# Will this change to a Trainium2 kernel pass its check?

The kernel runs 3 model parts in a row (persimmon, moonl, qwen317) on the 8 cores of one Trainium2 chip. It is written with Tile and Bass and kept as a source tree under src/, which a build step joins into one file. The check builds it, runs it in the instruction-level simulator with the race detector on, and compares the outputs with a reference. The source before the change passes.

## The change

~~~diff
--- a/src/common/places.py
+++ b/src/common/places.py
@@ -44,14 +44,15 @@
     "m_qT": (2, A + 10), "m_rot": (1.5, A + 12), "m_t1": (3, A + 13.5), "m_t2": (3, W + 121.5), "m_rotT": (1, W + 124.5),
     "m_qL": (5.75, A + 32), "m_p": (1.25, A + 56, A + 57.25, A + 58.5), "m_pT": (2, A + 18, A + 20), "m_mixL": (5.75, A + 24),
     "m_mixT": (2, A + 30), "m_one": (1 / 32, *(A + 55 + i / 32 for i in range(16))), "m_sq": (1, A + 38),
-    "m_x3": (6, A + 32), "m_h3": (2, A), "m_sqT": (2, A + 2), "m_x3_hi": (2, A + 4), "m_x3_lo": (2, A + 6), "m_root": (0.5, A + 8), "m_h3_all": (7.5, W + 88.5, W + 91, W + 96),
+    "m_x3": (6, A + 32), "m_h3": (2, A), "m_sqT": (2, A + 2), "m_x3_hi": (2, A + 4), "m_x3_lo": (2, A + 6), "m_root": (0.5, A + 8), "m_h3_all": (3.75, *(W + 88.5 + 3.75 * b for b in range(4))), "m_root_all": (2.5, W + 125.5),
+    "m_root_halves": (0.3125, A + 9.03125), "m_root_col": (1 / 32, A + 15.25),
     "m_hid": (5, A + 44), "m_hid_last": (0.125, A + 15), "m_th": (1.25, A + 10, A + 11.25), "m_gate": (1.25, A + 12.5, A + 13.75),
     "m_part": (3, W + 103.5, W + 88.5, A + 55, A + 58, W + 91.5), "m_arrived": (3, A, A + 3, A + 6, A + 16, A + 19), "m_y1": (3, W + 116),
 }
 QWEN = {
     "k_past": (4, A + 10, W + 106.5, W + 84, W + 110.5), "v_past": (16, W),
     "q_kT": (8, W + 16, A + 24), "q_w_qkv": (16, W + 60), "q_w_o": (8, W + 76),
-    "q_x_own": (0.75, A + 9.25), "q_mine": (1 / 32, A + 9), "q_xT_own": (0.375, W + 119), "q_xT": _const(4000, 3072), "q_yT": (0.375, W + 119.5),
+    "q_x_own": (0.75, A + 9.25), "q_mine": (1 / 32, A + 9), "q_over": (0.0625, A + 15.3125, A + 15.375), "q_eps_rows": (0.5, A + 13.9375), "q_eps": (1 / 32, A + 15.28125), "q_xT_own": (0.375, W + 119), "q_xT": _const(4000, 3072), "q_yT": (0.375, W + 119.5),
     "q_sqT": (3, W + 121), "q_h": (1, W + 31), "q_halves": (1, W + 32), "q_part": (1, W + 35), "q_arrived": (4, A + 39), "q_y2": (1, W + 44), "q_one": (0.125, W + 45),
     "q_qk": (1, W + 45.125), "q_u": (1, W + 46.125), "q_t": (1, W + 28), "q_sq2": (1, W + 29), "q_qkv": (0.75, W + 30),
     "q_qm": (1, A + 10), "q_p": (1, A + 11), "q_pT": (1, A + 12), "q_dot": (0.5, A + 13), "q_fresh": (0.0625, A + 13.5),
--- a/src/moonl/down.py
+++ b/src/moonl/down.py
@@ -42,6 +42,6 @@
     def add():
         for a, y in enumerate(ys):
             cols = slice(512 * a, 512 * a + 512)
-            ctx.nc.vector.tensor_tensor(plan.y[lo:hi, cols], y[lo:hi, :], plan.x3[lo:hi, cols], ALU.add)
+            ctx.nc.vector.scalar_tensor_tensor(plan.y[lo:hi, cols], y[lo:hi, :], plan.root_col[lo:hi, :], plan.x3[lo:hi, cols], ALU.mult, ALU.add)
     return add
 
--- a/src/moonl/oproj.py
+++ b/src/moonl/oproj.py
@@ -1,8 +1,7 @@
 from src.common import norms
-from src.common.exchange import gather_chunks
-from src.common.types import ACT, ALU, BF, ENGINES, F32, P
+from src.common.exchange import Exchange
+from src.common.types import ACT, ALU, BF, CORES, ENGINES, F32, P
 from src.moonl import config as c
-CHUNKS = (2, 4, 6)
 STEP = 3
 def blocks(ctx, plan, b):
     nc, n, y = ctx.nc, c.MY_TOKENS, ctx.mem.bank("m_x3T", [P, STEP, c.MY_TOKENS], F32, 4 + b)
@@ -17,33 +16,35 @@
     nc, n, count = ctx.nc, c.MY_TOKENS, c.KT // STEP
     own, sq = ctx.tile("m_h3", [P, c.KT, n], BF), ctx.tile("m_sqT", [P, c.KT, n], BF)
     plan.x3_hi, plan.x3_lo = ctx.tile("m_x3_hi", [P, c.KT, n], BF), ctx.tile("m_x3_lo", [P, c.KT, n], BF)
-    total, root = ctx.mem.bank("m_ss", [P, n], F32, 1), ctx.tile("m_root", [P, n], F32)
-    gain = lambda m: ctx.const.col("moonl_g_m", m)
+    total, plan.root = ctx.mem.bank("m_ss", [P, n], F32, 1), ctx.tile("m_root", [P, n], F32)
+    chunks = [ctx.tile("m_h3_all", [P, CORES, STEP * n], BF) for _ in range(count)]
+    plan.root_all = ctx.tile("m_root_all", [P, CORES, n], F32)
     def add_squares(b):
         for m in range(STEP * b, STEP * b + STEP):
             nc.tensor.matmul(total[:], ctx.const.ones[:], sq[:, m, :], start=m == 0, stop=m == c.KT - 1)
-    def halve(b, y):
-        part = slice(STEP * b, STEP * b + STEP)
-        nc.vector.tensor_copy(plan.x3_hi[:, part, :], y[:])
-        nc.vector.tensor_tensor(plan.x3_lo[:, part, :], y[:], plan.x3_hi[:, part, :], ALU.subtract)
-    with ctx.tc.manual_schedule(engines=ENGINES):
-        for b in range(count):
-            y = blocks(ctx, plan, b)
-            nc.scalar.activation(sq[:, STEP * b : STEP * b + STEP, :], y[:], ACT.Square)
+    with Exchange(ctx, [tile[:] for tile in [*chunks, plan.root_all]], "m_norm") as ex, ctx.tc.manual_schedule(engines=ENGINES):
+        for b, chunk in enumerate(chunks):
+            y, part = blocks(ctx, plan, b), slice(STEP * b, STEP * b + STEP)
+            for a in range(STEP):
+                nc.scalar.mul(own[:, STEP * b + a, :], y[:, a, :], ctx.const.col("moonl_g_m", STEP * b + a))
+            nc.scalar.activation(sq[:, part, :], y[:], ACT.Square)
+            ex.gather(chunk[:], own[:, part, :].rearrange("p k t -> p (k t)"))
             if b:
                 add_squares(b - 1)
-            if b < count - 1:
-                for a in range(STEP):
-                    nc.scalar.mul(own[:, STEP * b + a, :], y[:, a, :], gain(STEP * b + a))
-                halve(b, y)
+            nc.vector.tensor_copy(plan.x3_hi[:, part, :], y[:])
+            nc.vector.tensor_tensor(plan.x3_lo[:, part, :], y[:], plan.x3_hi[:, part, :], ALU.subtract)
         add_squares(count - 1)
-        norms.inverse_root(ctx, root[:], total[:], c.EPS, 1.0 / c.WIDTH)
-        for lo, hi in ((0, 2), (2, 6), (6, c.KT - STEP)):
-            nc.vector.tensor_tensor(own[:, lo:hi, :], own[:, lo:hi, :], root[:].unsqueeze(1).broadcast_to([P, hi - lo, n]), ALU.mult)
-        for a in range(STEP):
-            nc.vector.scalar_tensor_tensor(own[:, c.KT - STEP + a, :], y[:, a, :], gain(c.KT - STEP + a), root[:], ALU.mult, ALU.mult)
-        halve(count - 1, y)
-        plan.hg, plan.hg_arrived = gather_chunks(ctx, "m_norm", "m_h3_all", own[:].rearrange("p k t -> p (k t)"), n, CHUNKS)
+        norms.inverse_root(ctx, plan.root[:], total[:], c.EPS, 1.0 / c.WIDTH)
+        plan.hg = [(STEP * b, STEP * b + STEP, chunk) for b, chunk in enumerate(chunks)]
+        plan.hg_arrived = ex.gather(plan.root_all[:], plan.root[:])
+def root_column(ctx, plan):
+    nc, n, turned = ctx.nc, c.MY_TOKENS, ctx.mem.bank("m_root", [c.MY_TOKENS, 1], F32, 1)
+    halves, plan.root_col = ctx.tile("m_root_halves", [1, 2, n], BF), ctx.tile("m_root_col", [n, 1], F32)
+    nc.vector.tensor_copy(halves[:, 0, :], plan.root[0:1, :])
+    nc.vector.tensor_tensor(halves[:, 1, :], plan.root[0:1, :], halves[:, 0, :], ALU.subtract)
+    for k in range(2):
+        nc.tensor.matmul(turned[:], halves[:, k, :], ctx.const.ones[0:1, 0:1], start=k == 0, stop=k == 1)
+    nc.vector.tensor_copy(plan.root_col[:], turned[:])
 class Residual:
     def __init__(self, ctx, plan):
         self.ctx, self.plan, n = ctx, plan, c.MY_TOKENS
--- a/src/moonl/up.py
+++ b/src/moonl/up.py
@@ -32,16 +32,17 @@
                 if residual and lo == 0:
                     residual = residual.add(s)
         s.finish([plan.w_gu, *(h for _, _, h in plan.hg)], "full")
-        s.finish([plan.hid, *banks, *ths, *gates], "dve")
+        s.finish([plan.hid, plan.root_all, *banks, *ths, *gates], "dve")
         s.finish([plan.hid_last], "last")
 def _finish(ctx, plan, s, m, half, part, y, full, ths, gates):
     nc, pair = ctx.nc, s.count["dve"]
     th, gate = ths[pair % SLOTS], gates[pair % SLOTS]
     if part == 0:
-        s.wait("act", "full", full)
+        s.wait("dve", "full", full)
+        s.wait("act", "mid", s.add("mid", nc.vector.tensor_tensor(gate[:], y[:], plan.root_all[:, 4 * half : 4 * half + 4, :], ALU.mult)))
         s.wait("act", "dve", pair - SLOTS + 1)
-        s.wait("dve", "act", s.add("act", nc.scalar.activation(th[:], y[:], ACT.Tanh, scale=0.5)))
-        s.add("mid", nc.vector.scalar_tensor_tensor(gate[:], th[:], 1.0, y[:], ALU.add, ALU.mult))
+        s.wait("dve", "act", s.add("act", nc.scalar.activation(th[:], gate[:], ACT.Tanh, scale=0.5)))
+        s.add("mid", nc.vector.scalar_tensor_tensor(gate[:], th[:], 1.0, gate[:], ALU.add, ALU.mult))
         return
     out = plan.hid[:, m, :, 4 * half : 4 * half + 4, :].rearrange("p i r j -> p r i j")
     g4, u4 = (t.rearrange("p r (i j) -> p r i j", j=OWN) for t in (gate[:], y[:]))
--- a/src/qwen317/take.py
+++ b/src/qwen317/take.py
@@ -4,13 +4,16 @@
 from src.qwen317 import config as c
 OWN = slice(64, 80)
 BLOCKS = c.BEFORE // 128
-def prepare(ctx, plan, hi, lo):
+def prepare(ctx, plan, hi, lo, root):
     nc, mine = ctx.nc, ctx.mem.bank("q_mine", [P, 1], F32, 1)
     nc.tensor.matmul(mine[:], ctx.const.ones[OWN, :], plan.source[OWN, 16:17], start=True, stop=True)
     factor, plan.residual = ctx.tile("q_mine", [P, 1], F32), ctx.tile("q_x_own", [P, BLOCKS, c.BATCH], F32)
     nc.vector.tensor_copy(factor[:], mine[:])
     nc.vector.tensor_tensor(plan.residual[:], hi[:, :, OWN], lo[:, :, OWN], ALU.add)
-    nc.vector.tensor_scalar_mul(plan.residual[:], plan.residual[:], factor[:])
+    over = ctx.tile("q_over", [P, c.BATCH], F32)
+    nc.vector.reciprocal(over[:], root[:, OWN])
+    nc.vector.scalar_tensor_tensor(plan.residual[:], plan.residual[:], factor[:], over[:].unsqueeze(1).broadcast_to([P, BLOCKS, c.BATCH]),
+                                   ALU.mult, ALU.mult)
 def part(ctx, plan, hid, w_down):
     nc = ctx.nc
     ps, count = Banks(ctx, "q_part", [1]).next([P, BLOCKS, c.BATCH], F32), hid.shape[1]
@@ -37,12 +40,25 @@
     nc.vector.tensor_copy(y[:], ps[:])
     nc.scalar.activation(plan.squares[:].rearrange("p k (r b) -> p k r b", b=c.BATCH),
                          y[:].unsqueeze(2).broadcast_to([P, BLOCKS, times, c.BATCH]), ACT.Square)
+def epsilon(ctx, plan, root_all):
+    nc, over, times = ctx.nc, ctx.tile("q_over", [P, c.BATCH], F32), c.ROWS // c.BATCH
+    rows, column = ctx.tile("q_eps_rows", [1, 2, c.ROWS], BF), ctx.mem.bank("q_eps", [c.ROWS, 1], F32, 1)
+    plan.eps = ctx.tile("q_eps", [c.ROWS, 1], F32)
+    nc.vector.tensor_tensor(over[:], root_all[:, c.SOURCE, OWN], root_all[:, c.SOURCE, OWN], ALU.mult)
+    nc.vector.reciprocal(over[:], over[:])
+    by_row = lambda tile: tile.rearrange("p (r b) -> p r b", b=c.BATCH)
+    wide = over[0:1, :].unsqueeze(1).broadcast_to([1, times, c.BATCH])
+    nc.vector.tensor_copy(by_row(rows[:, 0, :]), wide)
+    nc.vector.tensor_tensor(by_row(rows[:, 1, :]), wide, by_row(rows[:, 0, :]), ALU.subtract)
+    for k in range(2):
+        nc.tensor.matmul(column[:], rows[:, k, :], ctx.const.ones[0:1, 0:1], start=k == 0, stop=k == 1)
+    nc.vector.tensor_scalar_mul(plan.eps[:], column[:], c.EPS)
 def norm(ctx, plan):
     nc, sums = ctx.nc, Banks(ctx, "q_ss", [1]).next([c.ROWS, 1], F32)
     one = plan.one = ctx.tile("q_one", [c.ROWS, 32], F32)
     for k in range(c.KT):
         nc.tensor.matmul(sums[:], plan.squares[:, k % BLOCKS, :], ctx.const.ones[:, 0:1], start=k == 0, stop=k == c.KT - 1)
-    nc.scalar.activation(one[:, 2:3], sums[:], ACT.Ln, bias=ctx.const.eps[c.EPS][:], scale=1.0 / c.WIDTH)
+    nc.scalar.activation(one[:, 2:3], sums[:], ACT.Ln, bias=plan.eps[:], scale=1.0 / c.WIDTH)
     nc.scalar.activation(one[:, 0:1], one[:, 2:3], ACT.Exp, scale=-0.5)
     nc.scalar.activation(one[:, 1:2], one[:, 2:3], ACT.Exp, scale=-1.0)
 
--- a/src/schedule.py
+++ b/src/schedule.py
@@ -86,7 +86,8 @@
     for quarter in range(4):
         q_loads.turn_keys(ctx, after, quarter, keys[quarter], ring)
     ctx.stage()
-    take.prepare(ctx, after, plan.x3_hi, plan.x3_lo)
+    m_oproj.root_column(ctx, plan)
+    take.prepare(ctx, after, plan.x3_hi, plan.x3_lo, plan.root)
     out.prepare(ctx, after)
     ctx.stage()
     ctx.stream.hold(plan.hg_arrived)
@@ -107,6 +108,7 @@
         q_loads.output(ctx, plan)
         output.store(1, plan.arrived)
         m_down.tile(ctx, before, 0)
+        take.epsilon(ctx, plan, before.root_all)
         m_down.tile(ctx, before, 1)
         take.total(ctx, plan)
         ps = q_heads.project(ctx, plan)
~~~

## Review

The diff multiplies y by plan.root_col inside add() of src/moonl/down.py, while y and plan.y rows are sliced lo:hi. This look, from that hunk, asks which rows lo:hi covers, and which engines and waits stand around add().

~~~text
$ cat -n src/moonl/down.py | sed -n '1,48p'
1	from src.common import order, sums
2	from src.common.arena import Banks
3	from src.common.exchange import Exchange
4	from src.common.pipeline import Pipeline
5	from src.common.types import ALU, BF, F32, OWN, P
6	from src.moonl import config as c
7	def begin(ctx, plan):
8	    plan.arrived = {i: ctx.tile("m_arrived", [P, c.WIDTH], BF) for i in range(c.TILES)}
9	    plan.y, plan.parts = ctx.tile("m_y1", [c.MY_TOKENS, c.WIDTH], BF), {}
10	    plan.pipe, plan.ring, plan.sums = Pipeline(ctx, "m_down"), Banks(ctx, "m_down", (0, 2, 3)), Banks(ctx, "m_sum", [6, 7, 1])
11	def tile(ctx, plan, i, engines=("act", "dve")):
12	    nc, part = ctx.nc, ctx.tile("m_part", [P, c.WIDTH], BF)
13	    banks = [plan.ring.next([P, 512], F32) for _ in range(c.WIDTH // 512)]
14	    with plan.pipe.section() as s:
15	        for a, y in enumerate(banks):
16	            cols = slice(512 * a, 512 * a + 512)
17	            for k in range(c.HT):
18	                last = nc.tensor.matmul(y[:], plan.hid[:, k, i].rearrange("p r j -> p (r j)"), plan.w_down[:, k, cols],
19	                                        start=k == 0, stop=k == c.HT - 1)
20	            engine = engines[(a + i) % len(engines)]
21	            s.wait(engine, "full", s.add("full", last))
22	            s.add(engine, nc.scalar.mul(part[:, cols], y[:], 0.5) if engine == "act" else nc.vector.tensor_scalar_mul(part[:, cols], y[:], 0.5))
23	            s.finish([y], engine)
24	        s.finish([plan.hid, plan.w_down], "full")
25	        s.finish([part], "act", "dve")
26	    plan.parts[i] = part
27	class Sends:
28	    def __init__(self, ctx, plan):
29	        self.ctx, self.plan = ctx, plan
30	    def first(self, tiles, behind):
31	        with Exchange(self.ctx, [tile[:] for tile in self.plan.arrived.values()], "m_down") as self.exchange:
32	            for i in tiles:
33	                self.tile(i)
34	                order.behind(self.ctx, self.exchange.trigger, behind, "the decode layer's rows go first")
35	    def tile(self, i):
36	        self.exchange.scatter(self.plan.arrived[i][:], self.plan.parts[i][:], "R (S j) f -> S (R j) f", j=OWN)
37	def collect(ctx, plan, tiles):
38	    n, lo, hi = c.MY_TOKENS, 32 * (OWN * min(tiles) // 32), OWN * (max(tiles) + 1)
39	    ys = [plan.sums.next([n, 512], F32) for _ in range(c.WIDTH // 512)]
40	    for a, y in enumerate(ys):
41	        sums.groups(ctx, y, lambda i: plan.arrived[i][:, 512 * a : 512 * a + 512], tiles, False)
42	    def add():
43	        for a, y in enumerate(ys):
44	            cols = slice(512 * a, 512 * a + 512)
45	            ctx.nc.vector.tensor_tensor(plan.y[lo:hi, cols], y[lo:hi, :], plan.x3[lo:hi, cols], ALU.add)
46	    return add
~~~

lo is a multiple of 32 by line 38 and hi is OWN*(max+1); Banks hands tile() its PSUM from banks 0, 2, 3 and collect() from 6, 7, 1, and no wait is written around add(). Banks comes from src/common/arena.py by line 2: how are banks and named tiles placed there?

~~~text
$ cat -n src/common/arena.py | sed -n '1,75p'
1	from contextlib import ExitStack
2	from src.common.places import PLACES, SBUF_KB
3	KB = 1024
4	BANK = 2 * KB
5	SIZE = {"bfloat16": 2, "float32": 4}
6	class Arena:
7	    def __init__(self, tc):
8	        self.stack, self.count, self.turns = ExitStack(), 0, {}
9	        self.sb = self.stack.enter_context(tc.sbuf_pool(name="arena", bufs=1))
10	        self.ps = self.stack.enter_context(tc.psum_pool(name="banks", bufs=1))
11	    def _tag(self, name):
12	        self.count += 1
13	        return f"{name}_{self.count}"
14	    def tile(self, name, shape, dtype):
15	        size, *slots = PLACES[name]
16	        turn = self.turns[name] = self.turns.get(name, -1) + 1
17	        offset, need = int(slots[turn % len(slots)] * KB), SIZE[dtype.name]
18	        for n in shape[1:]:
19	            need *= n
20	        assert need <= size * KB and offset + need <= SBUF_KB * KB and offset % 32 == 0, (name, need, size, offset)
21	        return self.sb.tile(shape, dtype, name=name, tag=self._tag(name), offset=offset)
22	    def bank(self, name, shape, dtype, bank):
23	        return self.ps.tile(shape, dtype, name=name, tag=self._tag(name), offset=bank * BANK)
24	    def close(self):
25	        self.stack.close()
26	class Banks:
27	    def __init__(self, ctx, name, banks):
28	        self.mem, self.name, self.banks, self.turn = ctx.mem, name, list(banks), 0
29	    def next(self, shape, dtype):
30	        bank = self.banks[self.turn % len(self.banks)]
31	        self.turn += 1
32	        return self.mem.bank(self.name, shape, dtype, bank)
~~~

The earlier lines left open where root_column, prepare and epsilon stand among the other calls. This look, from the schedule hunks of the diff, asks in which order the stages of src/schedule.py run and which calls precede and follow the three new calls.

~~~text
$ cat -n src/schedule.py | sed -n '58,137p'
58	        m_loads.o(ctx, plan, a - 1)
59	    if a == 1:
60	        m_loads.turn_lift(ctx, plan)
61	        q_loads.tables(ctx, later)
62	def moonl_begins(ctx, before, plan, a):
63	    plan.y0 = before.y
64	    if a < latent.CHUNKS:
65	        latent.squares(ctx, plan, a)
66	    if a == latent.CHUNKS - 1:
67	        latent.norm(ctx, plan)
68	def moonl(ctx, plan, after, finish_before):
69	    latent.turn_own(ctx, plan)
70	    latent.project(ctx, plan)
71	    with ctx.tc.manual_schedule(engines={mybir.EngineType.PE}):
72	        query.run(ctx, plan, lambda: latent.turn_all(ctx, plan))
73	        finish_before()
74	    output = exchange.Publish(ctx, "0", 0, plan.y0, [(0, p.TILES)])
75	    output.send()
76	    ctx.stream.hold(plan.lat_arrived)
77	    keys = [q_loads.keys(ctx, quarter) for quarter in range(4)]
78	    m_loads.o(ctx, plan, 2)
79	    m_loads.gate_up(ctx, plan)
80	    m_attention.run(ctx, plan)
81	    m_attention.lift(ctx, plan)
82	    ctx.stage()
83	    m_oproj.run(ctx, plan)
84	    ctx.stage()
85	    ring = Banks(ctx, "kT", [2, 3, 4, 5])
86	    for quarter in range(4):
87	        q_loads.turn_keys(ctx, after, quarter, keys[quarter], ring)
88	    ctx.stage()
89	    take.prepare(ctx, after, plan.x3_hi, plan.x3_lo)
90	    out.prepare(ctx, after)
91	    ctx.stage()
92	    ctx.stream.hold(plan.hg_arrived)
93	    m_loads.down(ctx, plan)
94	    q_loads.weights(ctx, after)
95	    q_loads.values(ctx, after)
96	    output.store(0)
97	    m_up.run(ctx, plan)
98	    ctx.stage()
99	    return output
100	def moonl_ends_and_qwen(ctx, before, plan, output):
101	    ctx.const.log_and_exp(ctx)
102	    m_down.begin(ctx, before)
103	    sends = m_down.Sends(ctx, before)
104	    with ctx.tc.manual_schedule(engines=ENGINES):
105	        take.part(ctx, plan, before.hid_last, before.w_down)
106	        ctx.stream.hold(plan.arrived)
107	        q_loads.output(ctx, plan)
108	        output.store(1, plan.arrived)
109	        m_down.tile(ctx, before, 0)
110	        m_down.tile(ctx, before, 1)
111	        take.total(ctx, plan)
112	        ps = q_heads.project(ctx, plan)
113	        take.norm(ctx, plan)
114	        q_heads.norm_and_turn(ctx, plan, ps)
115	        sends.first((0, 1), ctx.trigger)
116	        m_down.tile(ctx, before, 4)
117	        sends.tile(4)
118	        q_attention.queries(ctx, plan)
119	        m_down.collect(ctx, before, (0, 1))()
120	        exchange.publish(ctx, "1_a", 1, before.y, [(0, 2)])
121	        ctx.stage()
122	        m_down.tile(ctx, before, 2, ("act",))
123	        sends.tile(2)
124	        s = q_attention.scores(ctx, plan)
125	        q_attention.softmax(ctx, plan, s)
126	        m_down.tile(ctx, before, 3, ("act",))
127	        sends.tile(3)
128	        add = m_down.collect(ctx, before, (4,))
129	        q_attention.mix(ctx, plan)
130	        add()
131	        out.begin(ctx, plan, before.y)
132	        out.send(ctx, plan, before.y)
133	        m_down.collect(ctx, before, (2, 3))()
134	        warm.pe(ctx, 4, before.w_down[:, 0, :512], 2)
135	        out.store(ctx, plan)
136	        exchange.publish(ctx, "1_b", 1, before.y, [(2, 4)], direct=True)
137	def run(ctx):
~~~

src/common/arena.py showed that tiles take the next place in PLACES, in turn, from pools with explicit offsets, and that tile() checks size, bounds and an offset that is a multiple of 32 bytes. The schedule hunks of the diff put root_column before prepare, and epsilon between tile 0 and tile 1. From the diff's places hunk: which other tiles lie over the new offsets of m_h3_all, m_root_all, m_root_halves, m_root_col and the q_ tiles?

~~~text
$ cat -n src/common/places.py | sed -n '1,76p'
1	SBUF_KB = 207.5
2	W, A = 16.5, 145.0
3	def _const(byte, size):
4	    return (size / 1024, byte / 1024)
5	CONST = {
6	    "ident": _const(0, 256), "mask": _const(256, 256), "ones": _const(512, 256), "pick": _const(768, 32),
7	    "first_rows": _const(8096, 4096),
8	    "vec": _const(800, 480), "eps": (32 / 1024, 1280 / 1024, 1312 / 1024), "own16": _const(1344, 32), "own": _const(1376, 192),
9	    "source": _const(9248, 96), "vec_rows": _const(1632, 256), "vec_raw": _const(1888, 32), "vec_down": _const(1920, 64), "pick_i": _const(2848, 1152),
10	    "stats": (160 / 1024, *((2144 + 160 * i) / 1024 for i in range(4))),
11	    "rows": _const(4000, 4096),
12	    "b_up_row": _const(4000, 2048), "gb": _const(6048, 1024), "products": (0.5, 7072 / 1024, 7584 / 1024), "kind": _const(1984, 128), "rank": _const(2112, 32),
13	    "b_up_kinds": _const(16800, 64), "root_kinds": _const(16864, 32),
14	    "x_own": _const(8096, 4096),
15	    "q_raw": _const(8096, 1024), "q_raw_row": _const(9472, 1024), "own_row": _const(9120, 64), "head": _const(9184, 32), "head_block": _const(9216, 32),
16	    "table": _const(12192, 3072), "swing": _const(15264, 1536),
17	    "m_turn_k": _const(12192, 512), "m_turn_q": _const(12704, 512), "m_cs": _const(13216, 256),
18	    "spread": _const(7840, 256), "q_table": _const(13472, 2048), "of_batch": _const(15520, 1024),
19	}
20	PERSIMMON = {
21	    "w_qk_in": (4, *(W + 24 + 4 * n for n in range(4))), "w_v_in": (4, W + 40, W + 44), "w_qkv": (24, W),
22	    "w_o": (16, *(W + 24 + 16 * a for a in range(4))),
23	    "w_up": (16, *(W + 88.5 + 16 * m for m in range(2))),
24	    "w_down": (8, W, W + 8, W + 16, W + 120.5),
25	    "h": (24, A), "b_qkv": (1.5, A + 59.5), "bias": (1.5, W + 124.5), "moments": (1 / 32, 1568 / 1024, 1600 / 1024, 2784 / 1024, 2816 / 1024), "b_col": (1, A + 57),
26	    "x_half": (2, W + 88.5, W + 90.5), "x": (4, *(W + 92.5 + 4 * i for i in range(5))), "n1": (4, *(W + 112.5 + 4 * i for i in range(3))),
27	    "qT": (6, A + 24), "kT": (3, A + 30), "v": (3, A + 33), "sq": (2, A + 36), "qn": (2, A + 38, A + 40), "turned": (1, A + 42, A + 43),
28	    "tmp": (2, A + 44), "p": (1.5, A + 47, A + 48.5, A + 50), "pT": (1.5, A + 51.5, A + 53, A + 54.5),
29	    "one": (1 / 32, *(A + 56 + i / 32 for i in range(15))), "mix_out": (3, A + 56.5), "mix_in": (3, A + 59.5),
30	    "cs": (0.375, A + 46), "gain_swap": (0.125, A + 46.375), "gains": (0.25, A + 46.5), "gain_row": (0.25, A + 46.75),
31	    "shift": (1 / 32, A + 56.5 - 1 / 32), "minus_mean": (0.21875, A + 46.6875), "unit": (0.1875, A + 46.5),
32	    "sq2": (3, A + 51), "x1_hi": (3, A + 56.5), "x1_lo": (3, A + 32), "mean2": (0.375, A + 45), "root2": (0.375, A + 45.375),
33	    "rank_values": (0.375, A + 45.75), "rank_rounded": (0.1875, A + 46.125), "rank_all": (1.5, A + 36), "root_col": (1 / 32, A + 55.75, A + 55.75 + 1 / 32),
34	    "x1": (8, A + 24), "h2": (3.1875, A + 24), "h2_all": (6, A, A + 6, A + 12, A + 18),
35	    "hid": (12, A + 39), "relu": (1.5, A + 51, A + 52.5, A + 54), "y0": (4, A + 51),
36	    "part": (6, A + 56, A + 32), "arrived": (6, *(A + 6 * a for a in range(4))),
37	}
38	MOONL = {
39	    "m_w_q": (54, W + 24), "m_w_kv": (10.5, W + 78),
40	    "m_w_lift": (18, W + 88.5), "m_w_kT": (9, W + 106.5),
41	    "m_w_o": (12, W, W + 12, A + 39),
42	    "m_w_gu": (24, W + 24), "m_w_down": (12, W + 48),
43	    "m_n1": (3, W + 115.5), "m_h": (2, W + 118.5), "m_lat_own": (1, W + 120.5), "m_lat": (5, A), "m_latT": (5, A + 5),
44	    "m_qT": (2, A + 10), "m_rot": (1.5, A + 12), "m_t1": (3, A + 13.5), "m_t2": (3, W + 121.5), "m_rotT": (1, W + 124.5),
45	    "m_qL": (5.75, A + 32), "m_p": (1.25, A + 56, A + 57.25, A + 58.5), "m_pT": (2, A + 18, A + 20), "m_mixL": (5.75, A + 24),
46	    "m_mixT": (2, A + 30), "m_one": (1 / 32, *(A + 55 + i / 32 for i in range(16))), "m_sq": (1, A + 38),
47	    "m_x3": (6, A + 32), "m_h3": (2, A), "m_sqT": (2, A + 2), "m_x3_hi": (2, A + 4), "m_x3_lo": (2, A + 6), "m_root": (0.5, A + 8), "m_h3_all": (7.5, W + 88.5, W + 91, W + 96),
48	    "m_hid": (5, A + 44), "m_hid_last": (0.125, A + 15), "m_th": (1.25, A + 10, A + 11.25), "m_gate": (1.25, A + 12.5, A + 13.75),
49	    "m_part": (3, W + 103.5, W + 88.5, A + 55, A + 58, W + 91.5), "m_arrived": (3, A, A + 3, A + 6, A + 16, A + 19), "m_y1": (3, W + 116),
50	}
51	QWEN = {
52	    "k_past": (4, A + 10, W + 106.5, W + 84, W + 110.5), "v_past": (16, W),
53	    "q_kT": (8, W + 16, A + 24), "q_w_qkv": (16, W + 60), "q_w_o": (8, W + 76),
54	    "q_x_own": (0.75, A + 9.25), "q_mine": (1 / 32, A + 9), "q_xT_own": (0.375, W + 119), "q_xT": _const(4000, 3072), "q_yT": (0.375, W + 119.5),
55	    "q_sqT": (3, W + 121), "q_h": (1, W + 31), "q_halves": (1, W + 32), "q_part": (1, W + 35), "q_arrived": (4, A + 39), "q_y2": (1, W + 44), "q_one": (0.125, W + 45),
56	    "q_qk": (1, W + 45.125), "q_u": (1, W + 46.125), "q_t": (1, W + 28), "q_sq2": (1, W + 29), "q_qkv": (0.75, W + 30),
57	    "q_qm": (1, A + 10), "q_p": (1, A + 11), "q_pT": (1, A + 12), "q_dot": (0.5, A + 13), "q_fresh": (0.0625, A + 13.5),
58	    "q_mix": (0.1875, A + 13.625),
59	}
60	PLACES = CONST | PERSIMMON | MOONL | QWEN
~~~

A hazard named here: m_root_all must be awaited in the up stage, which lists it in a finish call of the diff. This look, from the up.py hunk, asks which waits bind the matmuls and the vector engine, and how part 1 uses y and gate.

~~~text
$ cat -n src/moonl/up.py | sed -n '1,60p'
1	from src.common.arena import Banks
2	from src.common.pipeline import Pipeline
3	from src.common.types import ACT, ALU, BF, CORES, F32, OWN, P
4	from src.moonl import config as c
5	from src.moonl import oproj
6	RING, SLOTS = 6, 2
7	def run(ctx, plan):
8	    nc, n = ctx.nc, c.MY_TOKENS
9	    plan.hid = ctx.tile("m_hid", [P, c.HT, c.TILES, CORES, OWN], BF)
10	    plan.hid_last = ctx.tile("m_hid_last", [P, c.HT, OWN], BF)
11	    ring = Banks(ctx, "m_gu", range(2, 2 + RING))
12	    banks = [ring.next([P, 4, n], F32) for _ in range(RING)]
13	    ths, gates = ([ctx.tile(name, [P, 4, n], F32) for _ in range(SLOTS)] for name in ("m_th", "m_gate"))
14	    pairs, residual = [(m, half) for m in range(c.HT) for half in range(2)], oproj.Residual(ctx, plan)
15	    with Pipeline(ctx, "m_up", ("full", "act", "mid", "dve", "last")).section() as s:
16	        for group in (pairs[: RING // 2], *([pair] for pair in pairs[RING // 2 :])):
17	            ys = {}
18	            for m, half in group:
19	                at = pairs.index((m, half))
20	                s.wait("tensor", "dve", at - RING // 2 + 1)
21	                for part in range(2):
22	                    ys[m, half, part] = banks[(2 * at + part) % RING]
23	            for lo, hi, h in plan.hg:
24	                h4 = h[:].rearrange("p r (k t) -> p r k t", t=n)
25	                for (m, half, part), y in ys.items():
26	                    for k in range(lo, hi):
27	                        last = nc.tensor.matmul(y[:], plan.w_gu[:, part, k, 128 * m : 128 * m + 128], h4[:, 4 * half : 4 * half + 4, k - lo, :],
28	                                                start=k == 0, stop=k == c.KT - 1)
29	                    if hi == c.KT:
30	                        full = s.add("full", last)
31	                        _finish(ctx, plan, s, m, half, part, y, full, ths, gates)
32	                if residual and lo == 0:
33	                    residual = residual.add(s)
34	        s.finish([plan.w_gu, *(h for _, _, h in plan.hg)], "full")
35	        s.finish([plan.hid, *banks, *ths, *gates], "dve")
36	        s.finish([plan.hid_last], "last")
37	def _finish(ctx, plan, s, m, half, part, y, full, ths, gates):
38	    nc, pair = ctx.nc, s.count["dve"]
39	    th, gate = ths[pair % SLOTS], gates[pair % SLOTS]
40	    if part == 0:
41	        s.wait("act", "full", full)
42	        s.wait("act", "dve", pair - SLOTS + 1)
43	        s.wait("dve", "act", s.add("act", nc.scalar.activation(th[:], y[:], ACT.Tanh, scale=0.5)))
44	        s.add("mid", nc.vector.scalar_tensor_tensor(gate[:], th[:], 1.0, y[:], ALU.add, ALU.mult))
45	        return
46	    out = plan.hid[:, m, :, 4 * half : 4 * half + 4, :].rearrange("p i r j -> p r i j")
47	    g4, u4 = (t.rearrange("p r (i j) -> p r i j", j=OWN) for t in (gate[:], y[:]))
48	    s.wait("dve", "full", full)
49	    s.wait("dve", "mid", s.count["mid"])
50	    if half:
51	        s.add("last", nc.vector.tensor_tensor(plan.hid_last[:, m, :], g4[:, 3, c.TILES - 1], u4[:, 3, c.TILES - 1], ALU.mult))
52	    for a in range(4):
53	        last = nc.vector.tensor_tensor(out[:, a], g4[:, a], u4[:, a], ALU.mult)
54	    s.add("dve", last)
~~~

Hazard: Exchange now opens before the projection in oproj.py and sends five gathers inside a manual schedule. This look, from the Exchange name in the diff, asks which semaphores and counts a gather uses, and what the return value of gather is.

~~~text
$ cat -n src/common/exchange.py | sed -n '1,80p'
1	from concourse import mybir
2	from concourse.replica_groups import get_cc_xor_peer_info
3	from src.common import order
4	from src.common.types import BF, CORES, GROUP, OWN, P
5	class Exchange:
6	    def __init__(self, ctx, outs, stream):
7	        self.ctx = ctx
8	        self.block = ctx.tc.collective(replica_groups=GROUP, shared_outs=outs, sems=len(outs), stream=stream)
9	    def __enter__(self):
10	        self.handle, self.sent = self.block.__enter__(), 0
11	        return self
12	    def __exit__(self, *error):
13	        return self.block.__exit__(*error)
14	    def _send(self, out, in_, **pattern):
15	        cc, sem = self.handle, self.handle.sems[self.sent]
16	        self.sent += 1
17	        inc = cc.remote_dma_broadcast_einops(out, in_, remote_sem=sem, **pattern)
18	        self.trigger = cc.last_trigger
19	        return cc.wait_inc(sem, inc, acquire=[out])
20	    def gather(self, out, in_, pattern="R p f -> S p R f", **sizes):
21	        return self._send(out, in_, repeat=pattern, sizes=sizes or None)
22	    def scatter(self, out, in_, pattern="R p S f -> S p R f", **sizes):
23	        return self._send(out, in_, rearrange=pattern, sizes=sizes or None)
24	def gather(ctx, stream, out, in_, pattern="R p f -> S p R f", **sizes):
25	    with Exchange(ctx, [out], stream) as ex:
26	        wait = ex.gather(out, in_, pattern, **sizes)
27	    ctx.trigger = ex.trigger
28	    return wait
29	def scatter(ctx, stream, out, in_, pattern="R p S f -> S p R f", **sizes):
30	    with Exchange(ctx, [out], stream) as ex:
31	        wait = ex.scatter(out, in_, pattern, **sizes)
32	    ctx.trigger = ex.trigger
33	    return wait
34	def gather_chunks(ctx, stream, place, own, n, counts):
35	    cuts = [sum(counts[:k]) for k in range(len(counts) + 1)]
36	    chunks = [(lo, hi, ctx.tile(place, [P, CORES, (hi - lo) * n], BF)) for lo, hi in zip(cuts, cuts[1:])]
37	    with Exchange(ctx, [tile[:] for _, _, tile in chunks], stream) as ex:
38	        for lo, hi, tile in chunks:
39	            last = ex.gather(tile[:], own[:, lo * n : hi * n])
40	    return chunks, last
41	def to_rank0(ctx, stream, pieces, wholes, own=lambda: None, then=lambda: None, engines=(mybir.EngineType.Pool, mybir.EngineType.SP)):
42	    tc = ctx.tc
43	    with tc.collective(replica_groups=GROUP, shared_outs=wholes, sems=1, stream=stream) as cc:
44	        (got,) = cc.sems
45	        for arm in tc.SwitchCoreId(list(engines), n=128):
46	            rank = arm.logical % CORES
47	            if rank:
48	                peer = get_cc_xor_peer_info(arm.logical, rank)
49	                for slot, mine in pieces:
50	                    cc.remote_dma(slot(rank), mine, remote_sem=got, pid=peer.peer_pid, routing_id=peer.peer_routing_id,
51	                                  dma_engine_mask=peer.peer_dma_mask)
52	            else:
53	                total = sum(bin(get_cc_xor_peer_info(arm.logical + r, r).peer_dma_mask).count("1") for r in range(1, CORES))
54	                cc.wait_entry_barrier(synchronizes=wholes)
55	                own()
56	                cc.wait_inc(got, total * len(pieces), acquire=wholes)
57	                then()
58	class Publish:
59	    def __init__(self, ctx, name, n, y, blocks, direct=False):
60	        self.ctx, self.name, at, half = ctx, name, 0, y.shape[-1] // 2
61	        whole = ctx.nc.dram_tensor(f"whole_{name}", [sum(hi - lo for lo, hi in blocks), CORES, OWN, y.shape[-1]], BF)
62	        self.pieces, self.own, self.stores = [], [], []
63	        for lo, hi in blocks:
64	            part, mine, one = whole[at : at + hi - lo], y[OWN * lo : OWN * hi, :], hi - lo == 1
65	            self.pieces.append((lambda rank, part=part, one=one: part[0, rank] if one else part[:, rank], mine))
66	            if direct:
67	                rows = [(ctx.outs[n][128 * i + OWN : 128 * i + 128, :], part[i - lo, 1:].rearrange("r j f -> (r j) f")) for i in range(lo, hi)]
68	                self.own += [(ctx.outs[n][128 * i : 128 * i + OWN, :], y[OWN * i : OWN * i + OWN, :]) for i in range(lo, hi)]
69	            else:
70	                rows = [(ctx.outs[n][128 * lo : 128 * hi, :], part.rearrange("i r j f -> (i r j) f"))]
71	                self.own.append((self.pieces[-1][0](0), mine))
72	            cuts = [slice(None)] if direct else [slice(0, half), slice(half, None)]
73	            self.stores += [(out[:, a], in_[:, a]) for out, in_ in rows for a in cuts]
74	            at += hi - lo
75	        self.flat = whole[:, :, :, :].rearrange("i r j f -> (i r j) f")
76	    def _copy(self, pairs, queue):
77	        return [queue.dma_start(out=out, in_=in_) for out, in_ in pairs]
78	    def run(self, pieces=(), wholes=()):
79	        sync = self.ctx.nc.sync
80	        to_rank0(self.ctx, f"publish_{self.name}", [*pieces, *self.pieces], [*wholes, self.flat],
~~~

Hazard: s.wait and s.add in up.py now carry a "mid" count waited for by the scalar engine, and a second "mid" increment per pair. This look, from the Pipeline import of down.py, asks how counts, waits and finish work.

~~~text
$ cat -n src/common/pipeline.py | sed -n '1,80p'
1	ENGINE = {"act": "scalar", "dve": "vector"}
2	class Pipeline:
3	    def __init__(self, ctx, name, counters=("full", "act", "dve")):
4	        self.ctx, self.name, self.sections = ctx, name, 0
5	        for c in counters:
6	            if c not in ctx.counters:
7	                ctx.counters[c] = ctx.tc.alloc_semaphore(c)
8	        self.sem = {c: ctx.counters[c] for c in counters}
9	    def section(self):
10	        self.sections += 1
11	        return Section(self)
12	class Section:
13	    def __init__(self, pipe):
14	        self.nc, self.sem, self.done = pipe.ctx.nc, pipe.sem, {}
15	        self.count = dict.fromkeys(pipe.sem, 0)
16	        self.guard = pipe.ctx.tc.tile_critical(name=f"{pipe.name}_{pipe.sections}", done=self.done)
17	    def __enter__(self):
18	        self.guard.__enter__()
19	        return self
20	    def __exit__(self, *error):
21	        self.finish([], *self.count)
22	        return self.guard.__exit__(*error)
23	    def add(self, counter, instruction):
24	        instruction.then_inc(self.sem[counter], 1)
25	        self.count[counter] += 1
26	        return self.count[counter]
27	    def wait(self, engine, counter, count):
28	        if count > 0:
29	            getattr(self.nc, ENGINE.get(engine, engine)).wait_ge(self.sem[counter], count)
30	    def finish(self, tiles, *counters):
31	        for c in counters:
32	            if self.count[c]:
33	                self.done.setdefault((self.sem[c], self.count[c]), []).extend(tiles)
~~~

pipeline.py showed plain counters with a guard; in exchange.py the Exchange class gives each send its own semaphore; by places.py m_root_halves ends at A+9.34375, inside q_x_own from A+9.25. Open: the vector engine writes gate before the scalar engine's wait on "dve", and who still needs m_root and x3_lo. From the oproj hunk: what do blocks, run and Residual read, write and wait for?

~~~text
$ cat -n src/moonl/oproj.py | sed -n '1,78p'
1	from src.common import norms
2	from src.common.exchange import gather_chunks
3	from src.common.types import ACT, ALU, BF, ENGINES, F32, P
4	from src.moonl import config as c
5	CHUNKS = (2, 4, 6)
6	STEP = 3
7	def blocks(ctx, plan, b):
8	    nc, n, y = ctx.nc, c.MY_TOKENS, ctx.mem.bank("m_x3T", [P, STEP, c.MY_TOKENS], F32, 4 + b)
9	    for a in range(STEP):
10	        m = STEP * b + a
11	        cols = slice(128 * (m % 4), 128 * (m % 4) + 128)
12	        nc.tensor.matmul(y[:, a, :], plan.y0[:n, 128 * m : 128 * m + 128], ctx.const.ident[:n, :n], start=True, stop=False)
13	        for k in range(c.KT):
14	            nc.tensor.matmul(y[:, a, :], plan.w_o[m // 4][:, k, cols], plan.mixT[:, k, :], start=False, stop=k == c.KT - 1)
15	    return y
16	def run(ctx, plan):
17	    nc, n, count = ctx.nc, c.MY_TOKENS, c.KT // STEP
18	    own, sq = ctx.tile("m_h3", [P, c.KT, n], BF), ctx.tile("m_sqT", [P, c.KT, n], BF)
19	    plan.x3_hi, plan.x3_lo = ctx.tile("m_x3_hi", [P, c.KT, n], BF), ctx.tile("m_x3_lo", [P, c.KT, n], BF)
20	    total, root = ctx.mem.bank("m_ss", [P, n], F32, 1), ctx.tile("m_root", [P, n], F32)
21	    gain = lambda m: ctx.const.col("moonl_g_m", m)
22	    def add_squares(b):
23	        for m in range(STEP * b, STEP * b + STEP):
24	            nc.tensor.matmul(total[:], ctx.const.ones[:], sq[:, m, :], start=m == 0, stop=m == c.KT - 1)
25	    def halve(b, y):
26	        part = slice(STEP * b, STEP * b + STEP)
27	        nc.vector.tensor_copy(plan.x3_hi[:, part, :], y[:])
28	        nc.vector.tensor_tensor(plan.x3_lo[:, part, :], y[:], plan.x3_hi[:, part, :], ALU.subtract)
29	    with ctx.tc.manual_schedule(engines=ENGINES):
30	        for b in range(count):
31	            y = blocks(ctx, plan, b)
32	            nc.scalar.activation(sq[:, STEP * b : STEP * b + STEP, :], y[:], ACT.Square)
33	            if b:
34	                add_squares(b - 1)
35	            if b < count - 1:
36	                for a in range(STEP):
37	                    nc.scalar.mul(own[:, STEP * b + a, :], y[:, a, :], gain(STEP * b + a))
38	                halve(b, y)
39	        add_squares(count - 1)
40	        norms.inverse_root(ctx, root[:], total[:], c.EPS, 1.0 / c.WIDTH)
41	        for lo, hi in ((0, 2), (2, 6), (6, c.KT - STEP)):
42	            nc.vector.tensor_tensor(own[:, lo:hi, :], own[:, lo:hi, :], root[:].unsqueeze(1).broadcast_to([P, hi - lo, n]), ALU.mult)
43	        for a in range(STEP):
44	            nc.vector.scalar_tensor_tensor(own[:, c.KT - STEP + a, :], y[:, a, :], gain(c.KT - STEP + a), root[:], ALU.mult, ALU.mult)
45	        halve(count - 1, y)
46	        plan.hg, plan.hg_arrived = gather_chunks(ctx, "m_norm", "m_h3_all", own[:].rearrange("p k t -> p (k t)"), n, CHUNKS)
47	class Residual:
48	    def __init__(self, ctx, plan):
49	        self.ctx, self.plan, n = ctx, plan, c.MY_TOKENS
50	        plan.x3 = ctx.tile("m_x3", [n, c.WIDTH], F32)
51	        self.banks = [ctx.mem.bank("m_x3", [n, 512], F32, bank) for bank in (0, 1)]
52	    def add(self, s):
53	        nc, plan, copied = self.ctx.nc, self.plan, []
54	        for a in range(c.WIDTH // 512):
55	            rows = self.banks[a % 2]
56	            if a >= 2:
57	                s.wait("tensor", "act", copied[a - 2])
58	            for m in range(4):
59	                for k, half in enumerate((plan.x3_hi, plan.x3_lo)):
60	                    last = nc.tensor.matmul(rows[:, 128 * m : 128 * m + 128], half[:, 4 * a + m, :], self.ctx.const.ident[:], start=k == 0, stop=k == 1)
61	            s.wait("act", "full", s.add("full", last))
62	            copied.append(s.add("act", nc.scalar.copy(plan.x3[:, 512 * a : 512 * a + 512], rows[:])))
63	        s.finish([self.ctx.const.ident, plan.x3_hi, plan.x3_lo], "full")
64	        s.finish([plan.x3, *self.banks], "act")
~~~

oproj.py showed own, sq and x3_hi as single tiles written in slices, m_ss in bank 1, Residual in banks 0 and 1, and no read of root there beyond run. Open are the sending of own in slices while others are written, and the source index. From c.SOURCE and root in the diff: where does src define SOURCE, ROWS and EPS, and who uses Exchange and residual?

~~~text
$ grep -rnE 'SOURCE|ROWS =|EPS =|BATCH =|ENGINES =|rank_all|Exchange\(|\.residual|plan\.one\b|plan\.source|_source|CORES =|const\.eps\b|"h2"' src
src/qwen317/config.py:3:EPS = 1e-6
src/qwen317/config.py:9:ROWS = GROUPS * PAIR
src/qwen317/config.py:10:SOURCE = 7
src/qwen317/attention.py:6:    nc, one = ctx.nc, plan.one
src/qwen317/attention.py:21:    nc, one = ctx.nc, plan.one
src/qwen317/loads.py:34:    plan.of_batch, plan.source = ctx.tile("of_batch", [P, c.BATCH, c.PAIR], BF), ctx.tile("source", [P, 3 * OWN], BF)
src/qwen317/loads.py:43:    g.memset(plan.source[:], 0.0)
src/qwen317/loads.py:44:    pid, rows = ctx.nc.sync.partition_id(), slice(OWN * c.SOURCE, OWN * c.SOURCE + OWN)
src/qwen317/loads.py:45:    small(ctx, plan.source[64:80, OWN : 2 * OWN], ctx.const.ident[rows, bass.ds(pid * OWN, OWN)], "sync")
src/qwen317/take.py:9:    nc.tensor.matmul(mine[:], ctx.const.ones[OWN, :], plan.source[OWN, 16:17], start=True, stop=True)
src/qwen317/take.py:10:    factor, plan.residual = ctx.tile("q_mine", [P, 1], F32), ctx.tile("q_x_own", [P, BLOCKS, c.BATCH], F32)
src/qwen317/take.py:12:    nc.vector.tensor_tensor(plan.residual[:], hi[:, :, OWN], lo[:, :, OWN], ALU.add)
src/qwen317/take.py:13:    nc.vector.tensor_scalar_mul(plan.residual[:], plan.residual[:], factor[:])
src/qwen317/take.py:22:    nc.vector.scalar_tensor_tensor(own[:], ps[:], 0.5, plan.residual[:], ALU.mult, ALU.add)
src/qwen317/take.py:42:    one = plan.one = ctx.tile("q_one", [c.ROWS, 32], F32)
src/qwen317/take.py:45:    nc.scalar.activation(one[:, 2:3], sums[:], ACT.Ln, bias=ctx.const.eps[c.EPS][:], scale=1.0 / c.WIDTH)
src/qwen317/heads.py:18:    nc, one = ctx.nc, plan.one
src/qwen317/out.py:16:        ctx.nc.tensor.matmul(plan.part_ps[32 * a : 32 * a + 32, :], plan.source[OWN, window], y1[OWN, lo : lo + HALF],
src/moonl/latent.py:9:        plan.one = ctx.tile("m_one", [P, 8], F32)
src/moonl/latent.py:11:    ctx.nc.scalar.activation(sq[:], plan.y0[:n, 512 * a : 512 * a + 512], ACT.Square, accum_out=plan.one[:n, a : a + 1])
src/moonl/latent.py:13:    nc, n, one = ctx.nc, c.MY_TOKENS, plan.one
src/moonl/down.py:31:        with Exchange(self.ctx, [tile[:] for tile in self.plan.arrived.values()], "m_down") as self.exchange:
src/moonl/config.py:4:EPS = 1e-6
src/moonl/config.py:11:ROWS = PAIRS * OWN
src/common/consts.py:4:ROWS = [("persimmon_g_a", 16), ("persimmon_b_a", 16)]
src/common/places.py:33:    "rank_values": (0.375, A + 45.75), "rank_rounded": (0.1875, A + 46.125), "rank_all": (1.5, A + 36), "root_col": (1 / 32, A + 55.75, A + 55.75 + 1 / 32),
src/common/places.py:34:    "x1": (8, A + 24), "h2": (3.1875, A + 24), "h2_all": (6, A, A + 6, A + 12, A + 18),
src/common/exchange.py:25:    with Exchange(ctx, [out], stream) as ex:
src/common/exchange.py:30:    with Exchange(ctx, [out], stream) as ex:
src/common/exchange.py:37:    with Exchange(ctx, [tile[:] for _, _, tile in chunks], stream) as ex:
src/common/exchange.py:87:            if arm.logical % CORES == 0:
src/common/types.py:7:ENGINES = {mybir.EngineType.PE, mybir.EngineType.Activation, mybir.EngineType.DVE}
src/common/types.py:8:CORES = 8
src/common/norms.py:4:    ctx.nc.scalar.activation(out, in_, ACT.Ln, bias=ctx.const.eps[eps][rows, :], scale=scale)
src/persimmon/down.py:36:    with Exchange(ctx, [t[:] for t in plan.arrived], "down") as ex, ctx.tc.manual_schedule(engines=ENGINES):
src/persimmon/down.py:37:        ln2.residual(ctx, plan)
src/persimmon/config.py:4:EPS = 1e-5
src/persimmon/ln2.py:37:    own, sq, hi, lo = (ctx.tile(name, [P, count, n], BF) for name, count in (("h2", c.KT + 1), ("sq2", c.KT), ("x1_hi", c.KT), ("x1_lo", c.KT)))
src/persimmon/ln2.py:43:    plan.ranks_all = ctx.tile("rank_all", [P, CORES, n], BF)
src/persimmon/ln2.py:52:    with Exchange(ctx, [tile[:] for _, _, tile in chunks] + [plan.ranks_all[:]], "ln2") as ex, ctx.tc.manual_schedule(engines=ENGINES):
(41 lines in all)
~~~

Open from the diff's take.py hunks: epsilon uses bank 1 between q_part and q_ss, and residual is now divided by root. This look asks how part, total and norm use bank 1 and residual, and in which order their engines release the bank.

~~~text
$ cat -n src/qwen317/take.py | sed -n '1,50p'
1	from src.common import exchange
2	from src.common.arena import Banks
3	from src.common.types import ACT, ALU, BF, CORES, F32, P
4	from src.qwen317 import config as c
5	OWN = slice(64, 80)
6	BLOCKS = c.BEFORE // 128
7	def prepare(ctx, plan, hi, lo):
8	    nc, mine = ctx.nc, ctx.mem.bank("q_mine", [P, 1], F32, 1)
9	    nc.tensor.matmul(mine[:], ctx.const.ones[OWN, :], plan.source[OWN, 16:17], start=True, stop=True)
10	    factor, plan.residual = ctx.tile("q_mine", [P, 1], F32), ctx.tile("q_x_own", [P, BLOCKS, c.BATCH], F32)
11	    nc.vector.tensor_copy(factor[:], mine[:])
12	    nc.vector.tensor_tensor(plan.residual[:], hi[:, :, OWN], lo[:, :, OWN], ALU.add)
13	    nc.vector.tensor_scalar_mul(plan.residual[:], plan.residual[:], factor[:])
14	def part(ctx, plan, hid, w_down):
15	    nc = ctx.nc
16	    ps, count = Banks(ctx, "q_part", [1]).next([P, BLOCKS, c.BATCH], F32), hid.shape[1]
17	    for b in range(BLOCKS):
18	        cols = slice(128 * b, 128 * b + 128)
19	        for k in range(count):
20	            nc.tensor.matmul(ps[:, b, :], w_down[:, k, cols], hid[:, k, :], start=k == 0, stop=k == count - 1)
21	    own, plan.xT = ctx.tile("q_xT_own", [P, BLOCKS, c.BATCH], BF), ctx.tile("q_xT", [P, CORES, BLOCKS * c.BATCH], BF)
22	    nc.vector.scalar_tensor_tensor(own[:], ps[:], 0.5, plan.residual[:], ALU.mult, ALU.add)
23	    plan.arrived = exchange.gather(ctx, "take", plan.xT[:], own[:].rearrange("p k b -> p (k b)"))
24	    plan.h = ctx.tile("q_h", [P, c.KT, 2 * c.BATCH], BF)
25	    nc.vector.memset(plan.h[:], 0.0)
26	def total(ctx, plan):
27	    nc, n = ctx.nc, BLOCKS * c.BATCH
28	    ps = Banks(ctx, "q_x", [4]).next([P, BLOCKS, c.BATCH], F32)
29	    for r in range(CORES):
30	        nc.tensor.matmul(ps[:].rearrange("p k b -> p (k b)"), ctx.const.ident[:], plan.xT[:, r, :], start=r == 0, stop=r == CORES - 1)
31	    y = ctx.tile("q_yT", [P, BLOCKS, c.BATCH], BF)
32	    plan.squares, times = ctx.tile("q_sqT", [P, BLOCKS, c.ROWS], BF), c.ROWS // c.BATCH
33	    gains = ctx.const.cols("qwen317_g_a", c.KT)
34	    for lo, hi in ((0, BLOCKS), (BLOCKS, c.KT)):
35	        nc.vector.tensor_tensor(plan.h[:, lo:hi, : c.BATCH], ps[:, : hi - lo, :],
36	                                gains[:, lo:hi].unsqueeze(2).broadcast_to([P, hi - lo, c.BATCH]), ALU.mult)
37	    nc.vector.tensor_copy(y[:], ps[:])
38	    nc.scalar.activation(plan.squares[:].rearrange("p k (r b) -> p k r b", b=c.BATCH),
39	                         y[:].unsqueeze(2).broadcast_to([P, BLOCKS, times, c.BATCH]), ACT.Square)
40	def norm(ctx, plan):
41	    nc, sums = ctx.nc, Banks(ctx, "q_ss", [1]).next([c.ROWS, 1], F32)
42	    one = plan.one = ctx.tile("q_one", [c.ROWS, 32], F32)
43	    for k in range(c.KT):
44	        nc.tensor.matmul(sums[:], plan.squares[:, k % BLOCKS, :], ctx.const.ones[:, 0:1], start=k == 0, stop=k == c.KT - 1)
45	    nc.scalar.activation(one[:, 2:3], sums[:], ACT.Ln, bias=ctx.const.eps[c.EPS][:], scale=1.0 / c.WIDTH)
46	    nc.scalar.activation(one[:, 0:1], one[:, 2:3], ACT.Exp, scale=-0.5)
47	    nc.scalar.activation(one[:, 1:2], one[:, 2:3], ACT.Exp, scale=-1.0)
~~~

Open: the new first write of gate in up.py comes before any wait on "dve" for the slot's last readers, all on the vector engine. This look asks, from the diff's s.wait and tile_critical in pipeline.py, what docs say of order between two instructions of one engine.

~~~text
$ grep -rnE 'same engine|same-engine|in program order|in order|write-after-read|WAR\b|drain|pipelin' docs
(library or docs, not printed)
~~~

The grep showed SOURCE = 7 and ln2.py:52 opening an Exchange like the new one; take.py frees bank 1 by a vector read at line 22. The documentation search pointed to docs/trainium-docs/engines/02-vector-engine.md, lines 313 to 349. Open: is the vector engine's new write of gate, after its own reads two pairs earlier, ordered without a wait?

~~~text
$ cat -n docs/trainium-docs/engines/02-vector-engine.md | sed -n '311,380p'
(library or docs, not printed)
~~~

The DVE page reports, as measured on trn2 in the default relaxed ordering mode and for two access patterns, stale reads of what the DVE op directly before wrote, with no semaphore between the two. Also not shown: how a gather of one slice of own is ordered with writes of its other slices, and the rule for overlapping pool tiles. Does the changed kernel pass?

## Verdict

1. The change gathers unnormalised rows in four chunks plus root_all, scales gate by root_all, scales the down sums by root_col, and gives Qwen a residual over root and an epsilon over root squared. 2. Values: gate and u both carried root before; gate is now rescaled and u's factor returns in down.py's add(). Qwen's norm removes a common factor per token; SOURCE = 7 matches hid_last, slot 3 of half 1. 3. Memory: the chunks fill W+88.5 to W+103.5, the span of the old slots; m_root_all ends at W+128. m_root_col lies above m_hid_last and below m_arrived at A+16. m_root_halves crosses q_x_own, allocated later; Tile likely waits, rule not read. 4. Bank 1: q_part is read at take.py:22 before epsilon, q_ss comes later; m_down.tile uses banks 0, 2, 3. 5. Up: the scalar engine's tanh waits for "mid"; the in-place vector operation waits for "act" (up.py:43), so it follows the first multiplication. up.py:49 guards the last read. The heaviest risk is the new gate write: up.py:42 ordered it behind the slot's reads two pairs earlier, and now the vector engine's own wait for "mid" (up.py:49) in the pair between does. The DVE page warns of read after write; a write after a read it leaves open. 7. Sending slices of own while others are written is open; ln2.py:52 opens a like Exchange. Both likely hold.

Forecast: passes.

## The check

~~~text
tile_stack_persimmon_moonl_qwen317.py: 46 modules, 1935 lines
Relative error of output 0 in the simulator: 3.818e-03
Relative error of output 1 in the simulator: 5.214e-03
Relative error of output 2 in the simulator: 5.512e-03
1 passed
~~~

## What the pass rests on

The check passed, with relative errors of 3.818e-03, 5.214e-03 and 5.512e-03. The order on which the changed up stage rests is likely the scalar engine's wait for "mid" before tanh reads gate. Which lines of src/moonl/up.py now carry that wait, and what else does the scalar engine wait for before that read?

~~~text
$ cat -n src/moonl/up.py | sed -n '15,56p'
15	    with Pipeline(ctx, "m_up", ("full", "act", "mid", "dve", "last")).section() as s:
16	        for group in (pairs[: RING // 2], *([pair] for pair in pairs[RING // 2 :])):
17	            ys = {}
18	            for m, half in group:
19	                at = pairs.index((m, half))
20	                s.wait("tensor", "dve", at - RING // 2 + 1)
21	                for part in range(2):
22	                    ys[m, half, part] = banks[(2 * at + part) % RING]
23	            for lo, hi, h in plan.hg:
24	                h4 = h[:].rearrange("p r (k t) -> p r k t", t=n)
25	                for (m, half, part), y in ys.items():
26	                    for k in range(lo, hi):
27	                        last = nc.tensor.matmul(y[:], plan.w_gu[:, part, k, 128 * m : 128 * m + 128], h4[:, 4 * half : 4 * half + 4, k - lo, :],
28	                                                start=k == 0, stop=k == c.KT - 1)
29	                    if hi == c.KT:
30	                        full = s.add("full", last)
31	                        _finish(ctx, plan, s, m, half, part, y, full, ths, gates)
32	                if residual and lo == 0:
33	                    residual = residual.add(s)
34	        s.finish([plan.w_gu, *(h for _, _, h in plan.hg)], "full")
35	        s.finish([plan.hid, plan.root_all, *banks, *ths, *gates], "dve")
36	        s.finish([plan.hid_last], "last")
37	def _finish(ctx, plan, s, m, half, part, y, full, ths, gates):
38	    nc, pair = ctx.nc, s.count["dve"]
39	    th, gate = ths[pair % SLOTS], gates[pair % SLOTS]
40	    if part == 0:
41	        s.wait("dve", "full", full)
42	        s.wait("act", "mid", s.add("mid", nc.vector.tensor_tensor(gate[:], y[:], plan.root_all[:, 4 * half : 4 * half + 4, :], ALU.mult)))
43	        s.wait("act", "dve", pair - SLOTS + 1)
44	        s.wait("dve", "act", s.add("act", nc.scalar.activation(th[:], gate[:], ACT.Tanh, scale=0.5)))
45	        s.add("mid", nc.vector.scalar_tensor_tensor(gate[:], th[:], 1.0, gate[:], ALU.add, ALU.mult))
46	        return
47	    out = plan.hid[:, m, :, 4 * half : 4 * half + 4, :].rearrange("p i r j -> p r i j")
48	    g4, u4 = (t.rearrange("p r (i j) -> p r i j", j=OWN) for t in (gate[:], y[:]))
49	    s.wait("dve", "full", full)
50	    s.wait("dve", "mid", s.count["mid"])
51	    if half:
52	        s.add("last", nc.vector.tensor_tensor(plan.hid_last[:, m, :], g4[:, 3, c.TILES - 1], u4[:, 3, c.TILES - 1], ALU.mult))
53	    for a in range(4):
54	        last = nc.vector.tensor_tensor(out[:, a], g4[:, a], u4[:, a], ALU.mult)
55	    s.add("dve", last)
~~~

Line 42 carries the new order: the scalar engine waits for "mid" after the vector engine's multiplication into gate, and line 44's tanh reads gate. For the first pair the wait of line 43 has a count of 0 or less and is not emitted. What does the check report when the wait of line 42 alone goes and the increment stays?

The wait for "mid" in line 42 of src/moonl/up.py orders the scalar engine's tanh of gate after the vector engine's multiplication of y by root_all into gate. Without it, in the first pair, no wait of lines 42 to 44 holds the scalar engine; the tanh can read the gate slot before it is written, while the vector engine still waits for "full". The read should find bytes of an earlier tensor in that place, so the kernel should fail as a bad read, or else as a data race on gate.

~~~diff
--- a/src/moonl/up.py
+++ b/src/moonl/up.py
@@ -39,7 +39,7 @@
     th, gate = ths[pair % SLOTS], gates[pair % SLOTS]
     if part == 0:
         s.wait("dve", "full", full)
-        s.wait("act", "mid", s.add("mid", nc.vector.tensor_tensor(gate[:], y[:], plan.root_all[:, 4 * half : 4 * half + 4, :], ALU.mult)))
+        s.add("mid", nc.vector.tensor_tensor(gate[:], y[:], plan.root_all[:, 4 * half : 4 * half + 4, :], ALU.mult))
         s.wait("act", "dve", pair - SLOTS + 1)
         s.wait("dve", "act", s.add("act", nc.scalar.activation(th[:], gate[:], ACT.Tanh, scale=0.5)))
         s.add("mid", nc.vector.scalar_tensor_tensor(gate[:], th[:], 1.0, gate[:], ALU.add, ALU.mult))
~~~

The build should pass and the simulator should stop with a bad read: the scalar engine's tanh at line 44 of src/moonl/up.py likely reads a gate slot that still holds another tensor's bytes.

~~~text
tile_stack_persimmon_moonl_qwen317.py: 46 modules, 1935 lines
E   concourse.bass_interp.WorkerFailure: Worker process crashed during simulation: 1 (exit code 1), 2 (exit code 1), 3 (exit code 1), 4 (exit code 1), 5 (exit code 1), 6 (exit code 1), 7 (exit code 1), 8 (exit code 1)
E   Worker 1 raised RuntimeError: Attempt to read data for sbuf tensor m_gate_4257 (id: 321) accessed memory that's potentially conflicting with
E     - k_past_3548 (debug: Some(OpDebugInfo(OpDebugInfoData { op_name: None, tensorizer_id: None, filename: Some("tile_stack_persimmon_moonl_qwen317.py"), lineno: Some(86), bass_funcname: Some("common_arena__Arena.tile"), kernel_name: Some("test_tile_stack_persimmon_moonl_qwen317:timed_kernel"), 
E    [len(self.mem_ids) = 358]
E   caused by RuntimeError: in instruction I-4354: OpDebugInfo(OpDebugInfoData { op_name: None, tensorizer_id: None, filename: Some("tile_stack_persimmon_moonl_qwen317.py"), lineno: Some(887), bass_funcname: Some("moonl_up___finish"), kernel_name: Some("test_tile_stack_persimmon_moonl_qwen317:timed_kernel"), 
E   (The other workers' errors are in this exception's `raised`, and on stderr.)
1 failed
~~~

## Why

In src/moonl/up.py the vector engine now multiplies y by plan.root_all into gate and increments "mid"; the scalar engine waits for that count before its tanh reads gate. When that wait alone was removed, all eight workers crashed; worker 1 reported that a read of m_gate in _finish accessed memory potentially conflicting with k_past. With the wait, the check passed. The runs do not isolate the other orders, such as the vector engine's new write of gate after its own reads two pairs earlier, or the gathers of slices of own in src/moonl/oproj.py.

In both passing versions the scalar engine's tanh in _finish followed a wait on the counter that its input's producer increments, "full" for y before the change and "mid" for gate after it; without the latter, a read of m_gate failed.

Read before the verdict: src/moonl/down.py:1-48, src/common/arena.py:1-75, src/schedule.py:58-137, src/common/places.py:1-76, src/moonl/up.py:1-60, src/common/exchange.py:1-80, src/common/pipeline.py:1-80, src/moonl/oproj.py:1-78, src/qwen317/take.py:1-50, docs/trainium-docs/engines/02-vector-engine.md:311-380.
